# Will this change to a Trainium2 kernel pass its check?

The kernel runs 3 model parts in a row (aimv2, helium, llama1b) on the 8 cores of one Trainium2 chip. It is written with Tile and Bass and kept as a source tree under src/, which a build step joins into one file. The check builds it, runs it in the instruction-level simulator with the race detector on, and compares the outputs with a reference. The source before the change passes.

## The change

~~~diff
--- a/src/order.py
+++ b/src/order.py
@@ -1,5 +1,5 @@
 ORDER = [
-    ("columns", 0), ("load", 23, False), ("columns", 1), ("a.residual",), ("zero", 0), ("zero", 1), ("zero", 2),
+    ("columns", 0), ("load", 8, False), ("columns", 1), ("load", 11, False), ("a.residual",), ("zero", 0), ("zero", 1), ("zero", 2),
     ("warm", 8, 7), ("g.turn", 0), ("a.squares", 0), ("a.squares", 1), ("a.squares", 2), ("a.squares", 3),
     ("warm", 2, 7), ("a.root", 0), ("a.scale", 0), ("a.root", 1), ("a.turn", 0), ("warm", 7, 7), ("a.scale", 1),
     ("a.root", 2), ("a.scale", 2), ("a.turn", 1), ("warm", 1, 7), ("a.root", 3), ("a.scale", 3), ("a.turn", 2),
@@ -9,7 +9,7 @@
     ("a.turn_p", 2, "dve"), ("a.scores", 0), ("a.mix", 2), ("a.norm", 3), ("a.turn_p", 3, "act"), ("a.norm", 0),
     ("a.mix", 3), ("a.turn_p", 0, "dve"), ("a.mix", 0), ("g.turn", 1), ("consts",), ("h.fold", 0), ("h.fold", 1),
     ("h.fold", 2), ("warm", 14, 3), ("core",), ("a.project", 1), ("a.sums_x1", 1), ("a.project", 3), ("a.project", 2),
-    ("a.sums_x1", 3), ("a.sums_x1", 2), ("h.fold", 3), ("h.fold", 4), ("h.fold", 5), ("a.gate", 1), ("load", 1),
+    ("a.sums_x1", 3), ("a.sums_x1", 2), ("h.fold", 3), ("h.fold", 4), ("h.fold", 5), ("a.gate", 1), ("load", 4), ("load", 1),
     ("load", 1), ("a.root_x1", 1), ("a.up", 1), ("load", 1), ("a.activate", 1), ("a.root_x1", 2), ("a.finish", 1),
     ("h.fold", 6), ("load", 3), ("load", 1), ("a.gate", 2), ("load", 1), ("a.root_x1", 3), ("a.up", 2), ("load", 1),
     ("a.activate", 2), ("a.turn_hid", 1), ("a.gate", 3), ("a.finish", 2), ("h.fold", 7), ("a.down", 1),
~~~

## Review

The change splits the first ("load", 23, False) of src/order.py into 8 and 11 around ("columns", 1), and adds a ("load", 4) later. Where does src/ define and consume the load step?

~~~text
$ grep -rnE load src
src/common/arena.py:24:            if steps.startswith("load:"):
src/common/arena.py:25:                return loading(*map(int, steps.split(":")[1:]), order)
src/common/arena.py:31:def loading(first, end, order):
src/common/arena.py:34:        if step[0] == "load":
src/common/stream.py:10:    def load(self, count, gated=True):
src/common/stream.py:18:            with tc.tile_critical(name=f"load{self.issued}", done=done) as section:
src/common/stream.py:24:        assert next(self.chunks, None) is None, "the order leaves loads out"
src/common/columns.py:13:def load(kit, group):
src/order.py:2:    ("columns", 0), ("load", 23, False), ("columns", 1), ("a.residual",), ("zero", 0), ("zero", 1), ("zero", 2),
src/order.py:12:    ("a.sums_x1", 3), ("a.sums_x1", 2), ("h.fold", 3), ("h.fold", 4), ("h.fold", 5), ("a.gate", 1), ("load", 1),
src/order.py:13:    ("load", 1), ("a.root_x1", 1), ("a.up", 1), ("load", 1), ("a.activate", 1), ("a.root_x1", 2), ("a.finish", 1),
src/order.py:14:    ("h.fold", 6), ("load", 3), ("load", 1), ("a.gate", 2), ("load", 1), ("a.root_x1", 3), ("a.up", 2), ("load", 1),
src/order.py:20:    ("a.sums_y", 3), ("load", 3), ("h.multiply", 0), ("h.root", 1), ("h.rotate", 0), ("h.multiply", 1), ("load", 3),
src/order.py:21:    ("h.turn", 0), ("a.rows", 3, "act"), ("h.rotate", 1), ("h.scores", 0, 1), ("h.scores", 0, 0), ("load", 1),
src/order.py:23:    ("h.turn_p", 0, 0, "dve"), ("h.scores", 1, 0), ("load", 1), ("l.turn_keys", 4, "dve"), ("h.mix", 0),
src/order.py:26:    ("h.norm", 1, 1), ("h.turn_p", 1, 0, "dve"), ("load", 1), ("a.turn_hid", 0), ("load", 2), ("h.scores", 2, 0),
src/order.py:27:    ("h.project", 0), ("h.norm", 2, 0), ("load", 1), ("h.turn_p", 1, 1, "act"), ("l.prepare",), ("h.scores", 2, 1),
src/order.py:30:    ("l.turn_keys", 7, "act"), ("load", 1), ("l.spread",), ("a.fold", 0), ("h.send_mix", 2), ("l.score",),
src/order.py:31:    ("l.softmax",), ("h.project", 1), ("load", 1), ("l.turn",), ("h.write", 0), ("l.own",), ("h.send", 1), ("l.mix",),
src/steps.py:5:from src.aimv2 import loads as a_loads
src/steps.py:14:from src.helium import loads as h_loads
src/steps.py:18:from src.llama1b import loads as l_loads
src/steps.py:24:    a_loads.tokens,
src/steps.py:25:    a_loads.projections,
src/steps.py:26:    a_loads.output,
src/steps.py:27:    a_loads.hidden,
src/steps.py:28:    h_loads.projections,
src/steps.py:29:    h_loads.output,
src/steps.py:30:    l_loads.keys,
src/steps.py:31:    l_loads.projections,
src/steps.py:32:    l_loads.values,
src/steps.py:33:    l_loads.output,
src/steps.py:36:    "load": lambda kit, *args: kit.stream.load(*args),
src/steps.py:37:    "columns": columns.load,
src/steps.py:44:    "a.residual": a_loads.residual,
src/chunks.py:13:def loads(name):
src/chunks.py:17:            return f"load:{at}:{at + n}"
src/build.py:76:        return load(module).resolve(there, f"{path_of(self.name)}:{line}")
src/build.py:83:        """scopes: the local names of the enclosing functions; top: whether n runs when the module is loaded."""
src/build.py:88:            home, new = load(self.modules[n.value.id]).resolve(n.attr, at)
(57 lines in all)
~~~

The grep showed stream.load at src/common/stream.py line 10 taking count and gated, and the chunk list in src/steps.py. What does gated=False leave out, and on which queue does a load issue?

~~~text
$ cat -n src/common/stream.py | sed -n '1,40p'
1	from src.common.order import wait_for
2	RING = 8
3	FIRST = 8
4	SHORT = 512
5	class Stream:
6	    def __init__(self, kit, lists):
7	        self.kit, self.issued = kit, 0
8	        self.ring = [kit.tc.alloc_semaphore(f"stream{i}") for i in range(RING)]
9	        self.chunks = (chunk for each in lists for chunk in each(kit))
10	    def load(self, count, gated=True):
11	        tc, nc = self.kit.tc, self.kit.nc
12	        for _ in range(count):
13	            chunk = next(self.chunks)
14	            landed = self.ring[self.issued % RING]
15	            cap = {} if self.issued < FIRST else {"max_dma_last_dim": SHORT}
16	            self.issued += 1
17	            done = {(landed, 16 * len(chunk)): [self.kit.arena.tile_of(chunk[0][0])[:]]}
18	            with tc.tile_critical(name=f"load{self.issued}", done=done) as section:
19	                for out, in_ in chunk:
20	                    nc.sync.dma_start(out, in_, **cap).then_inc(landed, 16)
21	            if gated and self.kit.last_matmul is not None:
22	                wait_for(tc, section, self.kit.last_matmul)
23	    def finish(self):
24	        assert next(self.chunks, None) is None, "the order leaves loads out"
~~~

The grep pointed to src/common/arena.py lines 24 to 34, where a lifetime named load is turned into a span of the order. How are these spans computed, and do they follow the changed order by themselves?

~~~text
$ cat -n src/common/arena.py | sed -n '1,80p'
1	from typing import NamedTuple
2	from src.common.dims import BANK, P, PSUM, SIZE
3	LIMIT = 190 * 1024
4	START, END = "start", "end"
5	class Buffer(NamedTuple):
6	    name: str
7	    shape: tuple
8	    dtype: object
9	    born: str
10	    dies: str
11	    count: int = 1
12	    rows: int = P
13	    shared: bool = False
14	    @property
15	    def bytes(self):
16	        n = SIZE[self.dtype]
17	        for d in self.shape:
18	            n *= d
19	        return -(-n // 32) * 32
20	    def life(self, index, order):
21	        def places(steps):
22	            if steps in (START, END):
23	                return [-1 if steps == START else len(order)]
24	            if steps.startswith("load:"):
25	                return loading(*map(int, steps.split(":")[1:]), order)
26	            every = self.count == 1 or self.shared
27	            mine = [i for i, s in enumerate(order) if s[0] in steps.split() and (every or s[1] == index)]
28	            assert mine, f"{self.name}: no step {steps} {index}"
29	            return mine
30	        return min(places(self.born)), max(places(self.dies))
31	def loading(first, end, order):
32	    places, done = [], 0
33	    for i, step in enumerate(order):
34	        if step[0] == "load":
35	            if done < end and done + step[1] > first:
36	                places.append(i)
37	            done += step[1]
38	    return places
39	def lay_out(buffers, order):
40	    placed, offsets = [], {}
41	    todo = [(b, i, *b.life(i, order)) for b in buffers for i in range(b.count)]
42	    todo.sort(key=lambda x: (x[2] - x[3], -x[0].bytes))
43	    for b, i, lo, hi in todo:
44	        assert lo <= hi, (b.name, i)
45	        start = 0
46	        for s, e in sorted((s, e) for s, e, l, h in placed if l <= hi and lo <= h):
47	            if start + b.bytes <= s:
48	                break
49	            start = max(start, e)
50	        placed.append((start, start + b.bytes, lo, hi))
51	        offsets[b.name, i] = start
52	    return offsets, max(e for _, e, _, _ in placed)
53	class Arena:
54	    def __init__(self, tc, stack, buffers, order):
55	        names = [b.name for b in buffers]
56	        assert len(set(names)) == len(names), "two buffers share a name"
57	        self.buffers = {b.name: b for b in buffers}
58	        self.offsets, top = lay_out(buffers, order)
59	        assert top <= LIMIT, f"the plan needs {top} bytes of SBUF"
60	        self.sbuf = stack.enter_context(tc.tile_pool(name="arena", bufs=1))
61	        self.psum = stack.enter_context(tc.tile_pool(name="banks", bufs=1, space=PSUM))
62	        self.tiles, self.turn = {}, {}
63	    def __call__(self, name, index=0):
64	        if (name, index) not in self.tiles:
65	            b = self.buffers[name]
66	            assert index < b.count, (name, index)
67	            label = name.replace(".", "_") + f"_{index}"
68	            self.tiles[name, index] = self.sbuf.tile([b.rows, *b.shape], b.dtype, name=label, offset=self.offsets[name, index])
69	        return self.tiles[name, index]
70	    def all_of(self, name):
71	        return [self(name, i) for i in range(self.buffers[name].count)]
72	    def tile_of(self, view):
73	        return next(t for t in self.tiles.values() if t[:].tensor.name == view.tensor.name)
74	    def bank(self, ring, shape, dtype):
75	        turn = self.turn[ring] = self.turn.get(ring, -1) + 1
76	        index = ring[turn % len(ring)]
77	        return self.psum.tile(list(shape), dtype, name=f"bank{index}", offset=index * BANK)
~~~

The grep pointed to src/chunks.py line 17, which forms the lifetime string from chunk indices. How many chunks are there, and in what order?

~~~text
$ cat -n src/chunks.py | sed -n '1,60p'
1	CHUNKS = (
2	    ("a.tokens", 4),
3	    ("a.projections", 3),
4	    ("a.output", 1),
5	    ("a.hidden", 7),
6	    ("h.projections", 9),
7	    ("h.output", 4),
8	    ("l.keys", 4),
9	    ("l.projections", 6),
10	    ("l.values", 4),
11	    ("l.output", 4),
12	)
13	def loads(name):
14	    at = 0
15	    for other, n in CHUNKS:
16	        if other == name:
17	            return f"load:{at}:{at + n}"
18	        at += n
19	    raise KeyError(name)
~~~

The grep showed that the src/steps.py list of loads begins with a_loads.tokens at line 24. Which functions do the steps call?

~~~text
$ cat -n src/steps.py | sed -n '1,80p'
1	from src import received
2	from src.aimv2 import attend as a_attend
3	from src.aimv2 import ffn as a_ffn
4	from src.aimv2 import fold as a_fold
5	from src.aimv2 import loads as a_loads
6	from src.aimv2 import norm_in as a_in
7	from src.aimv2 import outproj as a_out
8	from src.aimv2 import output as a_output
9	from src.aimv2 import qkv as a_qkv
10	from src.aimv2.plan import IN
11	from src.common import columns, warm
12	from src.helium import attend as h_attend
13	from src.helium import fold as h_fold
14	from src.helium import loads as h_loads
15	from src.helium import outproj as h_out
16	from src.helium import qkv as h_qkv
17	from src.llama1b import cache as l_cache
18	from src.llama1b import loads as l_loads
19	from src.llama1b import mix as l_mix
20	from src.llama1b import outproj as l_out
21	from src.llama1b import qkv as l_qkv
22	from src.llama1b import scores as l_scores
23	LOADS = [
24	    a_loads.tokens,
25	    a_loads.projections,
26	    a_loads.output,
27	    a_loads.hidden,
28	    h_loads.projections,
29	    h_loads.output,
30	    l_loads.keys,
31	    l_loads.projections,
32	    l_loads.values,
33	    l_loads.output,
34	]
35	STEPS = {
36	    "load": lambda kit, *args: kit.stream.load(*args),
37	    "columns": columns.load,
38	    "zero": received.zero,
39	    "open": received.open_all,
40	    "core": lambda kit: setattr(kit, "core", kit.nc.sync.partition_id()),
41	    "warm": warm.warm,
42	    "consts": lambda kit: kit.const.rest(),
43	    "g.turn": lambda kit, group: columns.turn(kit, group, IN),
44	    "a.residual": a_loads.residual,
45	    "a.squares": a_in.squares,
46	    "a.root": a_in.root,
47	    "a.scale": a_in.scale,
48	    "a.turn": a_in.turn,
49	    "a.query_key": a_qkv.query_key,
50	    "a.values": a_qkv.values,
51	    "a.scores": a_attend.scores,
52	    "a.norm": a_attend.norm,
53	    "a.turn_p": a_attend.turn_p,
54	    "a.mix": a_attend.mix,
55	    "a.project": a_out.project,
56	    "a.sums_x1": a_out.sums,
57	    "a.root_x1": a_ffn.root,
58	    "a.gate": a_ffn.gate,
59	    "a.up": a_ffn.up,
60	    "a.activate": a_ffn.activate,
61	    "a.finish": a_ffn.finish,
62	    "a.turn_hid": a_ffn.turn_hid,
63	    "a.down": a_ffn.down,
64	    "a.fold": a_fold.fold,
65	    "a.sums_y": a_fold.sums,
66	    "a.rows": a_output.write,
67	    "h.fold": h_fold.fold_halves,
68	    "h.root": h_qkv.root,
69	    "h.multiply": h_qkv.multiply,
70	    "h.rotate": h_qkv.rotate_heads,
71	    "h.turn": h_qkv.turn,
72	    "h.scores": h_attend.scores,
73	    "h.norm": h_attend.norm,
74	    "h.turn_p": h_attend.turn_p,
75	    "h.mix": h_attend.mix,
76	    "h.send_mix": h_attend.send_mix,
77	    "h.project": h_out.project,
78	    "h.send": h_out.send,
79	    "h.write": h_out.write,
80	    "l.turn_keys": l_cache.turn_keys,
~~~

CHUNKS puts h.projections at chunks 15 to 23, so the four moved chunks 19 to 22 lie in it, and order lines 10 to 12 run h.fold 0 to 5 before the new ("load", 4). Hazards: folds reading unwritten weights, changed arena offsets, and changed ring counts. Which tiles do the Helium chunks write?

~~~text
$ cat -n src/helium/loads.py | sed -n '1,60p'
1	import concourse.bass as bass
2	from src.common.dims import P, cols
3	from src.helium.config import KD, KO, Y
4	def halves(kit, buffer, name, pieces, slots):
5	    w = kit.ins[name][:, :].rearrange("(m p k) c -> p m (k c)", p=P, m=2)
6	    n = slots // pieces * kit.ins[name].shape[1]
7	    for i in range(pieces):
8	        tile = kit.arena(buffer, i)[:].rearrange("p m k c -> p m (k c)")
9	        yield [(tile[:, m], w[:, m, i * n : (i + 1) * n]) for m in range(2)]
10	def projections(kit):
11	    for buffer, name, pieces in (("h.q_raw", "helium_w_q", 4), ("h.k_raw", "helium_w_k", 2), ("h.v_raw", "helium_w_v", 2)):
12	        yield from halves(kit, buffer, name, pieces, KD)
13	    names = ("helium_cos", "helium_sin")
14	    yield [(kit.arena("h.angles")[:, i], kit.ins[n][:, :].rearrange("(t p) e -> p t e", p=P)) for i, n in enumerate(names)]
15	def output(kit):
16	    w = [kit.ins["helium_w_o"][:, bass.ds(kit.core * P + half * Y, P)].rearrange("(k p) c -> p k c", p=P) for half in range(2)]
17	    for i in range(4):
18	        yield [(kit.arena("h.w_o", i)[:, :, half, :], w[half][:, cols(i, KO // 4), :]) for half in range(2)]
~~~

The order prints h.fold 3, 4 and 5 ahead of the moved load. Which parts of which tiles does h.fold read and write, and on what engine?

~~~text
$ cat -n src/helium/fold.py | sed -n '1,60p'
1	from src.common.dims import ACT, ALU
2	from src.helium.config import E, HEADS, KD
3	PARTS = (("h.q_raw", 4, 0, HEADS * E), ("h.k_raw", 2, HEADS * E, E), ("h.v_raw", 2, HEADS * E + E, E))
4	def fold_halves(kit, k):
5	    w, second, g = kit.arena("h.w"), kit.arena("h.w_part", k % 2), kit.arena("g.helium_g_a")
6	    for name, pieces, at, n in PARTS:
7	        raw, part = kit.arena(name, k * pieces // KD)[:, 1, k % (KD // pieces), :], second[:, at : at + n]
8	        kit.nc.scalar.activation(part, raw, ACT.Copy, scale=g[:, 1, k : k + 1])
9	    for name, pieces, at, n in PARTS:
10	        first, part = kit.arena(name, k * pieces // KD)[:, 0, k % (KD // pieces), :], second[:, at : at + n]
11	        kit.nc.vector.scalar_tensor_tensor(w[:, k, at : at + n], first, g[:, 0, k : k + 1], part, ALU.mult, ALU.add)
~~~

The chunks after q_raw 0 to 3 are k_raw 0, 1 and v_raw 0, 1, hence 19 to 22, and src/helium/fold.py lines 7 and 10 read k_raw and v_raw in every fold, from fold 0 on. Where does the main program hand over the order to be run?

~~~text
$ cat -n src/main.py | sed -n '1,70p'
1	from contextlib import ExitStack
2	from src import schedule
3	from src.order import ORDER
4	from src.steps import LOADS
5	from src.aimv2 import config as a_config
6	from src.aimv2 import plan as a_plan
7	from src.common import columns, consts, warm
8	from src.common.arena import Arena
9	from src.common.kit import Kit
10	from src.common.pipeline import Pipelines
11	from src.common.stream import Stream
12	from src.helium import config as h_config
13	from src.helium import plan as h_plan
14	from src.llama1b import config as l_config
15	from src.llama1b import plan as l_plan
16	BUFFERS = consts.BUFFERS + warm.BUFFERS + columns.BUFFERS + a_plan.BUFFERS + h_plan.BUFFERS + l_plan.BUFFERS
17	def input_shard_spec():
18	    return {**a_config.SHARDS, **h_config.SHARDS, **l_config.SHARDS}
19	def tile_stack_aimv2_helium_llama1b_kernel(tc, ins, outs):
20	    with ExitStack() as stack:
21	        arena = Arena(tc, stack, BUFFERS, ORDER)
22	        kit = Kit(tc, tc.nc, ins, outs, arena, stack)
23	        kit.const = consts.Consts(kit)
24	        kit.stream, kit.pipelines = Stream(kit, LOADS), Pipelines(kit)
25	        schedule.run(kit, ORDER)
~~~

A read ahead of any write of a tile needs a rule in the library. Where does lib/ speak of a tile that is read before it is written, of uninitialized data or of a release without a writer?

~~~text
$ grep -rnE '[Uu]ninit|before.{0,30}writ|never written|unwritten|no writer|[Nn]ot written|without.{0,20}writ' lib/concourse
(library or docs, not printed)
~~~

main.py hands the order to schedule.run at line 25. Does src/schedule.py run the steps exactly as listed?

~~~text
$ cat -n src/schedule.py | sed -n '1,60p'
1	from src.common.order import in_written_order
2	from src.steps import STEPS
3	def run(kit, order):
4	    with in_written_order(kit.tc):
5	        for name, *args in order:
6	            STEPS[name](kit, *args)
7	    kit.stream.finish()
~~~

The folds read the k_raw and v_raw tiles by index. Where else over src/ are these tiles touched, for example zeroed at the start?

~~~text
$ grep -rnE 'k_raw|v_raw|q_raw|memset|memzero|partition_id|kit\.core' src
src/aimv2/loads.py:17:    core = kit.nc.gpsimd.partition_id()
src/common/consts.py:23:        nc.vector.memset(self.minus_half[:], -0.5)
src/common/consts.py:25:            nc.vector.memset(t[:], 1.0)
src/common/consts.py:26:        nc.vector.memset(arena("c.nothing")[:], 0.0)
src/common/consts.py:28:            nc.vector.memset(getattr(self, name)[:], 0.0)
src/steps.py:40:    "core": lambda kit: setattr(kit, "core", kit.nc.sync.partition_id()),
src/received.py:9:    kit.nc.vector.memset(kit.arena(*AT_HOME[which])[:], 0.0)
src/helium/plan.py:12:    Buffer("h.q_raw", (2, KD // 4, HEADS * E), BF16, loads("h.projections"), "h.fold", 4, shared=True),
src/helium/plan.py:13:    Buffer("h.k_raw", (2, KD // 2, E), BF16, loads("h.projections"), "h.fold", 2, shared=True),
src/helium/plan.py:14:    Buffer("h.v_raw", (2, KD // 2, E), BF16, loads("h.projections"), "h.fold", 2, shared=True),
src/helium/fold.py:3:PARTS = (("h.q_raw", 4, 0, HEADS * E), ("h.k_raw", 2, HEADS * E, E), ("h.v_raw", 2, HEADS * E + E, E))
src/helium/loads.py:11:    for buffer, name, pieces in (("h.q_raw", "helium_w_q", 4), ("h.k_raw", "helium_w_k", 2), ("h.v_raw", "helium_w_v", 2)):
src/helium/loads.py:16:    w = [kit.ins["helium_w_o"][:, bass.ds(kit.core * P + half * Y, P)].rearrange("(k p) c -> p k c", p=P) for half in range(2)]
~~~

src/ shows only the load writing the k_raw and v_raw tiles. The earlier grep over lib/ pointed to lib/concourse/bass_interp_rust.pyi lines 453 to 465. What does the simulator do when a read meets unwritten bytes or bytes of another tensor?

~~~text
$ cat -n lib/concourse/bass_interp_rust.pyi | sed -n '445,475p'
(library or docs, not printed)
~~~

The simulator stub says that, with its check of uninitialized reads on, as it is by default, a read of unwritten bytes or of bytes last written through another tensor raises; a refusal by the build stays open. The read hazard itself rests on fold.py lines 7 to 11, loads.py lines 10 to 12 and order lines 10 to 12. Which result does the check give?

## Verdict

1. The first two loads now sum to 8 + 11 = 19 chunks instead of 23. Chunks 19 to 22 move to ("load", 4), after h.fold 5.
2. By src/chunks.py, h.projections begins at 4 + 3 + 1 + 7 = 15. By src/helium/loads.py line 11, q_raw takes 15 to 18, k_raw 19 and 20, v_raw 21 and 22.
3. Every h.fold reads all of PARTS (fold.py lines 6 to 11). Fold 0 reads k_raw 0 and v_raw 0. Scalar and vector read them.
4. Before, the loads stood ahead of the folds in the order, so the reads followed the writes. Now src/schedule.py runs the steps as listed, and folds 0 to 5 precede the load. A later write can at most wait for these reads; the grep for k_raw and v_raw showed no other writer.
5. Memory: both buffers are born with the first h.projections load (helium/plan.py), still in ("load", 11), so lay_out reserves their bytes. That the whole plan stays under LIMIT was not computed: open, light.
6. Ring: chunk numbers and counts per semaphore are unchanged in stream.py.
7. The simulator stub says that reads of unwritten bytes raise while its check of uninitialized reads is on, the default. A build refusal is not excluded. The first fold likely stops as a bad read.

Forecast: bad read.

## The check

~~~text
tile_stack_aimv2_helium_llama1b.py: 47 modules, 1281 lines
E   concourse.bass_interp.WorkerFailure: Worker process crashed during simulation: 1 (exit code 1), 2 (exit code 1), 3 (exit code 1), 4 (exit code 1), 5 (exit code 1), 6 (exit code 1), 7 (exit code 1), 8 (exit code 1)
E   Worker 1 raised RuntimeError: Attempt to read data for sbuf tensor h_k_raw_0_612 (id: 109) accessed memory that's uninitialized [len(self.mem_ids) = 244]
E   caused by RuntimeError: in instruction I-613: OpDebugInfo(OpDebugInfoData { op_name: None, tensorizer_id: None, filename: Some("tile_stack_aimv2_helium_llama1b.py"), lineno: Some(791), bass_funcname: Some("helium_fold__fold_halves"), kernel_name: Some("test_tile_stack_aimv2_helium_llama1b:timed_kernel"), 
E   (The other workers' errors are in this exception's `raised`, and on stderr.)
1 failed
~~~

## Finding the cause

The check failed with an uninitialized read of h_k_raw_0_612 in fold_halves, on src/helium/fold.py. The chunks of k_raw 0 and v_raw 0, 19 and 21, have to return ahead of ("h.fold", 0), and pipeline.py line 37 can set last_matmul. What would a gated load there wait for, and does the pipeline use the sync queue?

~~~text
$ cat -n src/common/pipeline.py | sed -n '1,45p'
1	from src.common.matmul import accumulate
2	SETS = 6
3	ENGINES = ("pe", "act", "dve")
4	class Job:
5	    def __init__(self, bank, view, pairs):
6	        self.bank, self.view, self.pairs, self.out = bank, view, list(pairs), []
7	    def to(self, engine, issue, *tiles):
8	        self.out.append((engine, issue, tiles))
9	        return self
10	class Pipelines:
11	    def __init__(self, kit):
12	        self.kit, self.used = kit, 0
13	        self.sets = [[kit.tc.alloc_semaphore(f"pipe_{e}{i}") for e in ENGINES] for i in range(SETS)]
14	    def run(self, name, jobs):
15	        kit = self.kit
16	        sems = dict(zip(ENGINES, self.sets[self.used % SETS]))
17	        self.used += 1
18	        counts, tiles = dict.fromkeys(ENGINES, 0), {e: [] for e in ENGINES}
19	        queues, done = {"act": kit.nc.scalar, "dve": kit.nc.vector}, {}
20	        with kit.tc.tile_critical(name=f"{name}{self.used}", done=done) as section:
21	            for job in jobs:
22	                accumulate(kit, job.view, job.pairs)
23	                kit.last_matmul.then_inc(sems["pe"], 1)
24	                counts["pe"] += 1
25	                tiles["pe"] += [job.bank[:]] + [kit.arena.tile_of(ap)[:] for pair in job.pairs for ap in pair]
26	                before = "pe"
27	                for engine, issue, used in job.out:
28	                    if engine != before:
29	                        queues[engine].wait_ge(sems[before], counts[before])
30	                    before = engine
31	                    issue().then_inc(sems[engine], 1)
32	                    counts[engine] += 1
33	                    tiles[engine] += [job.bank[:], *(t[:] for t in used)]
34	            for e in ENGINES:
35	                if counts[e]:
36	                    done[sems[e], counts[e]] = list({ap.tensor.name: ap for ap in tiles[e]}.values())
37	        kit.last_matmul = section
~~~

The same message leaves the placement open. Which lines of src/ put work on the sync queue, so that a load that waits for a matmul could stand ahead of them?

~~~text
$ grep -rnE 'sync\.|nc\.sync|wait_inc|open_all' src
src/aimv2/output.py:11:    kit.nc.sync.dma_start(kit.outs[0][cols(t), :], rows[:])
src/common/stream.py:20:                    nc.sync.dma_start(out, in_, **cap).then_inc(landed, 16)
src/common/columns.py:14:    rows, at, queue = kit.arena(f"g.rows{group}"), 0, kit.nc.sync
src/common/exchange.py:23:        self.cc.wait_inc(slot, inc, acquire=[dst])
src/common/exchange.py:43:                    self.cc.wait_inc(one, each, acquire=[part])
src/common/exchange.py:45:                self.cc.wait_inc(slots[0], CORES * each, acquire=dst)
src/common/exchange.py:49:        self.cc.wait_inc(self.done, self.completions, acquire_for_writing=self.sources, block_collective=True)
src/steps.py:39:    "open": received.open_all,
src/steps.py:40:    "core": lambda kit: setattr(kit, "core", kit.nc.sync.partition_id()),
src/received.py:10:def open_all(kit):
src/llama1b/outproj.py:28:    kit.nc.sync.dma_start(kit.outs[2][:, :], y[:])
src/helium/outproj.py:21:        kit.nc.sync.dma_start(rows, kit.arena("h.y_all", i)[:, :, m, :])
~~~

The pipeline gate would be a whole section (pipeline.py line 37), and the sync queue also carries columns, partition_id, output rows and stream loads. The moved load goes after ("a.turn", 3), where the latest transpose is the likely gate and both first folds are still ahead. Does the check pass with the four chunks there?

The message names an uninitialized read of h_k_raw_0_612, raised in fold_halves. The change lowered the opening loads from 23 chunks to 8 + 11 = 19 and put chunks 19 to 22 into ("load", 4) after ("h.fold", 5) in src/order.py. By src/chunks.py h.projections starts at chunk 15, and src/helium/loads.py line 11 gives 19 and 20 to k_raw and 21 and 22 to v_raw. src/helium/fold.py lines 6 to 11 read all three parts in each fold, and src/schedule.py runs steps as written. Fold 0 thus reads k_raw 0, after q_raw 0, before any load of it has been issued, and no wait can order it behind a write that is written later.

~~~diff
--- a/src/order.py
+++ b/src/order.py
@@ -3,13 +3,13 @@
     ("warm", 8, 7), ("g.turn", 0), ("a.squares", 0), ("a.squares", 1), ("a.squares", 2), ("a.squares", 3),
     ("warm", 2, 7), ("a.root", 0), ("a.scale", 0), ("a.root", 1), ("a.turn", 0), ("warm", 7, 7), ("a.scale", 1),
     ("a.root", 2), ("a.scale", 2), ("a.turn", 1), ("warm", 1, 7), ("a.root", 3), ("a.scale", 3), ("a.turn", 2),
-    ("warm", 2, 7), ("a.turn", 3), ("warm", 2, 7), ("a.query_key", 1, 0), ("a.query_key", 0, 0),
+    ("warm", 2, 7), ("a.turn", 3), ("load", 4), ("warm", 2, 7), ("a.query_key", 1, 0), ("a.query_key", 0, 0),
     ("a.query_key", 1, 1), ("a.scores", 1), ("a.query_key", 0, 1), ("a.values", 0), ("a.norm", 1), ("a.values", 1),
     ("a.turn_p", 1, "dve"), ("a.scores", 2), ("zero", 3), ("open",), ("a.mix", 1), ("a.scores", 3), ("a.norm", 2),
     ("a.turn_p", 2, "dve"), ("a.scores", 0), ("a.mix", 2), ("a.norm", 3), ("a.turn_p", 3, "act"), ("a.norm", 0),
     ("a.mix", 3), ("a.turn_p", 0, "dve"), ("a.mix", 0), ("g.turn", 1), ("consts",), ("h.fold", 0), ("h.fold", 1),
     ("h.fold", 2), ("warm", 14, 3), ("core",), ("a.project", 1), ("a.sums_x1", 1), ("a.project", 3), ("a.project", 2),
-    ("a.sums_x1", 3), ("a.sums_x1", 2), ("h.fold", 3), ("h.fold", 4), ("h.fold", 5), ("a.gate", 1), ("load", 4), ("load", 1),
+    ("a.sums_x1", 3), ("a.sums_x1", 2), ("h.fold", 3), ("h.fold", 4), ("h.fold", 5), ("a.gate", 1), ("load", 1),
     ("load", 1), ("a.root_x1", 1), ("a.up", 1), ("load", 1), ("a.activate", 1), ("a.root_x1", 2), ("a.finish", 1),
     ("h.fold", 6), ("load", 3), ("load", 1), ("a.gate", 2), ("load", 1), ("a.root_x1", 3), ("a.up", 2), ("load", 1),
     ("a.activate", 2), ("a.turn_hid", 1), ("a.gate", 3), ("a.finish", 2), ("h.fold", 7), ("a.down", 1),
~~~

The check likely passes: chunks 19 to 22 are issued ahead of ("h.fold", 0), so each fold waits for a write of its k_raw and v_raw tile. The split around ("columns", 1) and the deferral of the four chunks out of the opening burst both remain, and the chunk total is unchanged.

~~~text
tile_stack_aimv2_helium_llama1b.py: 47 modules, 1281 lines
Relative error of output 0 in the simulator: 3.845e-03
Relative error of output 1 in the simulator: 5.928e-03
Relative error of output 2 in the simulator: 7.244e-03
1 passed
~~~

The fix was run again with one part left out at a time (lines of the changed kernel):
- src/order.py:6: needed; without it: E   ValueError: min() iterable argument is empty
- src/order.py:12: needed; without it: E   StopIteration

## Why

In src/order.py the changed order listed 8 + 11 = 19 chunks at the start and left chunks 19 to 22 to a ("load", 4) after ("h.fold", 5). By src/chunks.py and src/helium/loads.py those chunks fill the two h.k_raw and two h.v_raw tiles, yet fold_halves in src/helium/fold.py reads a piece of each buffer in every fold, and src/schedule.py calls the steps as listed. The check stopped in fold_halves on an uninitialized read of h_k_raw_0_612. With ("load", 4) moved to follow ("a.turn", 3), ahead of ("h.fold", 0), the check passed. In these runs, the order that listed the loads of h.k_raw and h.v_raw after the first folds failed, while the source before the change and the repaired order, which list them before ("h.fold", 0), passed.

Read before the verdict: src/common/stream.py:1-40, src/common/arena.py:1-80, src/chunks.py:1-60, src/steps.py:1-80, src/helium/loads.py:1-60, src/helium/fold.py:1-60, src/main.py:1-70, src/schedule.py:1-60, lib/concourse/bass_interp_rust.pyi:445-475.
